# Will this change to a Trainium2 kernel pass its check?

The kernel runs 3 model parts in a row (gemma270, modernb, openelm) on the 8 cores of one Trainium2 chip. It is written with Tile and Bass and kept as a source tree under src/, which a build step joins into one file. The check builds it, runs it in the instruction-level simulator with the race detector on, and compares the outputs with a reference. The source before the change passes.

## The change

~~~diff
--- a/src/modernb/attend.py
+++ b/src/modernb/attend.py
@@ -22,10 +22,9 @@
         if a >= len(self.score_banks):
             pe.wait_ge(self.sem["exp"], a - len(self.score_banks) + 1)
         out = self.score_banks[a % len(self.score_banks)][:, 0:512]
-        for part in range(2):
-            pick = core.tile(f"m.keys{part}")[:, :, a, :].rearrange("p r (j i) -> p j r i", i=16)
-            pe.matmul(out[:, cols(part, 256)], core.tile("m.q")[:, a].rearrange("p s n -> p (s n)"), pick, start=part == 0, stop=False, skip_group_check=True)
-        pe.matmul(out, core.tile("ident")[:], core.tile("m.mask")[:], start=False, stop=True, skip_group_check=True).then_inc(self.sem["scores"], 1)
+        pick = core.tile("m.keys")[:, :, a, :].rearrange("p r (j i) -> p j r i", i=16)
+        pe.matmul(out, core.tile("m.q")[:, a].rearrange("p s n -> p (s n)"), pick, start=True, stop=False)
+        pe.matmul(out, core.tile("ident")[:], core.tile("m.mask")[:], start=False, stop=True).then_inc(self.sem["scores"], 1)
     def top(self, a):
         v = self.core.nc.vector
         v.wait_ge(self.sem["scores"], a + 1)
@@ -67,7 +66,7 @@
             pe.wait_ge(self.sem["act_out"], a - 1)
             pe.wait_ge(self.sem["dve_out"], a - 1)
         for j in range(KEY_TILES):
-            done = pe.matmul(self.mix_banks[a % 2][:, 0:P], self.core.tile(f"m.vals{j // 2}")[:, j % 2, cols(a)], self.pt[a % 2][:, j, :], start=j == 0, stop=j == KEY_TILES - 1)
+            done = pe.matmul(self.mix_banks[a % 2][:, 0:P], self.core.tile("m.vals")[:, j, cols(a)], self.pt[a % 2][:, j, :], start=j == 0, stop=j == KEY_TILES - 1)
         done.then_inc(self.sem["mixed"], 1)
     def out(self, a, half):
         nc, rows = self.core.nc, slice(64 * half, 64 * half + 64)
@@ -76,7 +75,7 @@
         op(self.core.tile("m.mix")[rows, a, :], self.mix_banks[a % 2][rows, rows]).then_inc(self.sem[sem], 1)
     def run(self):
         core, sem = self.core, self.sem
-        tiles = [core.tile(t) for t in ("m.q", "m.keys0", "m.keys1", "m.mask", "m.vals0", "m.vals1", "m.mix", "ident")]
+        tiles = [core.tile(t) for t in ("m.q", "m.keys", "m.mask", "m.vals", "m.mix", "ident")]
         done = {(sem[k], PAIRS // 2 if k.endswith("copy") else PAIRS): [] for k in SIGNALS}
         work = [*self.score_banks, *self.turn_banks, *self.mix_banks, *self.p, *self.pt, self.tops, self.totals, self.invs]
         done[(sem["act_out"], PAIRS)] = done[(sem["dve_out"], PAIRS)] = tiles + work
--- a/src/modernb/config.py
+++ b/src/modernb/config.py
@@ -1,5 +1,4 @@
 TOKENS = 64
-HALF = 32
 DIM = 768
 DIM_TILES = 6
 PAIRS = 6
--- a/src/modernb/plan.py
+++ b/src/modernb/plan.py
@@ -1,10 +1,10 @@
 from src.common.arena import Buf
 from src.common.hw import BF16, F32, I32
 from src.common.stream import rows_of
-from src.modernb.config import DIM_TILES, HALF, HIDDEN_TILES, TOKENS
+from src.modernb.config import DIM_TILES, HIDDEN_TILES, TOKENS
 def buffers():
     n = TOKENS
-    b = [
+    return [
         Buf("m.turn_rows", [2, 4, 32], BF16, "late", "late", parts=n),
         Buf("m.turn_raw", [2, 32], BF16, "load", "late", parts=n),
         Buf("m.cos", [n], F32, "late", "m.qkv"),
@@ -15,23 +15,18 @@
         Buf("m.x", [DIM_TILES, n], BF16, "g1.postA", "m.out"),
         Buf("m.x1", [DIM_TILES, n], F32, "m.out", "m.ffn"),
         Buf("m.xb", [DIM_TILES, n], BF16, "m.out", "m.out"),
-        Buf("m.h", [DIM_TILES, n], BF16, "g1.postA", "m.qkv"),
-        Buf("m.q", [DIM_TILES, 2, n], BF16, "g1.postA", "m.att"),
+        Buf("m.h", [DIM_TILES, n], BF16, "m.qkv", "m.qkv"),
+        Buf("m.k", [DIM_TILES, n], BF16, "m.qkv", "m.att"),
+        Buf("m.v", [768], BF16, "m.qkv", "m.att", parts=n),
+        Buf("m.q", [DIM_TILES, 2, n], BF16, "m.qkv", "m.att"),
+        Buf("m.keys", [8, DIM_TILES, n], BF16, "g1.ffnB", "m.att"),
+        Buf("m.vals", [4, 768], BF16, "g1.ffnB", "m.att"),
         Buf("m.mix", [DIM_TILES, n], BF16, "m.att", "m.out"),
         Buf("m.h2", [DIM_TILES, n], BF16, "m.out", "m.ffn"),
         Buf("m.hid", [HIDDEN_TILES, n], BF16, "m.ffn", "m.ffn"),
         Buf("m.y", [DIM_TILES, n], BF16, "m.ffn", "end"),
         Buf("m.y_rows", [768], BF16, "m.ffn", "end", parts=n),
     ]
-    for part in range(2):
-        first = "m.qkv" if part else "g1.postA"
-        b += [
-            Buf(f"m.k{part}", [DIM_TILES, HALF], BF16, first, "m.att"),
-            Buf(f"m.v{part}", [768], BF16, first, "m.att", parts=HALF),
-            Buf(f"m.keys{part}", [8, DIM_TILES, HALF], BF16, "g1.attB", "m.att"),
-            Buf(f"m.vals{part}", [2, 768], BF16, "g1.attB", "m.att"),
-        ]
-    return b
 def weights(ins):
     w = lambda name: ins[f"modernb_{name}"][:, :]
     return [
--- a/src/modernb/qkv.py
+++ b/src/modernb/qkv.py
@@ -4,51 +4,48 @@
 from src.common.hw import ACT, ALU, BF16, F32, P
 from src.common.matmul import chain, cols, project
 from src.common.order import as_written
-from src.modernb.config import DIM_TILES, G_A, HALF, TOKENS
+from src.modernb.config import DIM_TILES, G_A, TOKENS
 from src.modernb.norm import layer_norm
-def cut_of(part):
-    return slice(part * HALF, (part + 1) * HALF)
-def exchange(core, part):
-    return Exchange(core, [core.tile(f"m.{t}{part}") for t in ("keys", "vals")], 2)
+def exchange(core):
+    return Exchange(core, [core.tile("m.keys"), core.tile("m.vals")], 2)
 def take(core, g, engine):
     last = min(g.first + g.size, 2 * TOKENS)
     src = core.tile("g.x" + g.tag)[:, :, 0 : last - g.first].rearrange("p k (i s) -> p k i s", s=2)[:, :, :, 1]
     dst = core.tile("m.x")[:, :, g.first // 2 : last // 2]
     engine.tensor_copy(dst[:, 0:5, :], src)
     engine.tensor_copy(dst[:, 5, :], src[:, 0, :])
-def turned(core, banks, weight, h, part, scale):
+def turned(core, banks, weight, h, scale):
     nc = core.nc
-    shape = [P, DIM_TILES, HALF]
-    ps = view(core.arena.bank(banks[0], [DIM_TILES * HALF]), DIM_TILES, HALF)
+    shape = [P, DIM_TILES, TOKENS]
+    ps = view(core.arena.bank(banks[0], [DIM_TILES * TOKENS]), DIM_TILES, TOKENS)
     for o in range(DIM_TILES):
         project(core, ps[:, o, :], weight, cols(o), h, DIM_TILES)
     x = core.tmp("m_raw", shape, BF16)
     nc.scalar.activation(x[:], ps, ACT.Copy, scale=scale)
     a, b = core.tmp("work_a", shape, F32), core.tmp("work_b", shape, F32)
-    spread = lambda t: core.tile(t)[:, cut_of(part)].unsqueeze(1).to_broadcast(shape)
+    spread = lambda t: core.tile(t)[:].unsqueeze(1).to_broadcast(shape)
     nc.vector.tensor_tensor(a[:], x[:], spread("m.cos"), ALU.mult)
     ps, done = rope.rotated(core, banks[1], x[:].rearrange("p k n -> p (k n)"))
-    nc.vector.tensor_tensor(b[:], ps.rearrange("p (k n) -> p k n", n=HALF), spread("m.sin"), ALU.mult)
+    nc.vector.tensor_tensor(b[:], ps.rearrange("p (k n) -> p k n", n=TOKENS), spread("m.sin"), ALU.mult)
     return a, b, done
-def keys_values(core, part, ex, banks, gap):
+def keys_values(core, ex, banks):
     nc, w = core.nc, core.stream
-    x, h = (core.tile(t)[:, :, cut_of(part)] for t in ("m.x", "m.h"))
-    k, v, keys, vals = (core.tile(f"m.{t}{part}") for t in ("k", "v", "keys", "vals"))
+    x, h, k, v, keys, vals = (core.tile("m." + t) for t in ("x", "h", "k", "v", "keys", "vals"))
     with as_written(core, "PE"):
-        layer_norm(core, h, x, x, G_A, banks[0:2], gap)
-        a, b, _ = turned(core, banks[1:3], w["m.w_k"], h, part, 1.0)
+        layer_norm(core, h[:], x[:], x[:], G_A, banks[0:2])
+        a, b, _ = turned(core, banks[1:3], w["m.w_k"], h, 1.0)
         nc.vector.tensor_tensor(k[:], a[:], b[:], ALU.add)
         ex.gather(keys[:].rearrange("p r k n -> p r (k n)"), k[:].rearrange("p k n -> p (k n)"), "R p f -> S p R f", keys)
         for half in range(2):
             ps, out = core.arena.bank(banks[half], [384]), slice(384 * half, 384 * half + 384)
-            chain(core, ps[0:HALF, 0:384], [(h[:, d, :], w["m.w_v"][:, d, out]) for d in range(DIM_TILES)])
-            nc.scalar.copy(v[:, out], ps[0:HALF, 0:384])
+            chain(core, ps[0:TOKENS, 0:384], [(h[:, d, :], w["m.w_v"][:, d, out]) for d in range(DIM_TILES)])
+            nc.scalar.copy(v[:, out], ps[0:TOKENS, 0:384])
         ex.gather(vals[:], v[:], "R (j i) e -> S (R i) j e", vals, i=16)
-def queries(core, part, banks):
+def queries(core, banks):
     with as_written(core, "PE"):
-        a, b, matmul = turned(core, banks, core.stream["m.w_q"], core.tile("m.h")[:, :, cut_of(part)], part, 0.125)
+        a, b, matmul = turned(core, banks, core.stream["m.w_q"], core.tile("m.h"), 0.125)
     for head in range(2):
         rows = slice(64 * head, 64 * head + 64)
-        done = core.nc.vector.tensor_tensor(core.tile("m.q")[rows, :, head, cut_of(part)], a[rows], b[rows], ALU.add)
+        done = core.nc.vector.tensor_tensor(core.tile("m.q")[rows, :, head, :], a[rows], b[rows], ALU.add)
     return matmul, done
 
--- a/src/schedule.py
+++ b/src/schedule.py
@@ -110,15 +110,11 @@
         g_attend.attend(core, 1, B)
         m_qkv.take(core, A, core.nc.gpsimd)
         core.nc.gpsimd.memset(core.tile("m.q")[:], 0.0)
-        ex = m_qkv.exchange(core, 0)
-        m_qkv.keys_values(core, 0, ex, (3, 3, 3), gap=0)
-        ex.close()
         g_project.project_out(core, 1, B)
-        _, done = m_qkv.queries(core, 0, (3, 3))
         g_output.send(core, A, (3, 3))
-    ex = m_qkv.exchange(core, 1)
+    ex = m_qkv.exchange(core)
     core.stream.release("g1.w_o")
-    ffn = Ffn(core, 1, B, [done])
+    ffn = Ffn(core, 1, B)
     core.stream.release(*g_plan.gated_weights(1))
     with behind(core, *ffn.end):
         ffn.add()
@@ -127,15 +123,15 @@
 def modernb(core, ex):
     weights = o_plan.weights(core.ins)
     core.stream.queue(weights[:1])
-    m_qkv.keys_values(core, 1, ex, (6, 5, 4), gap=1600)
+    m_qkv.keys_values(core, ex, (6, 5, 4))
     ex.close()
-    last = m_qkv.queries(core, 1, (6, 5))
+    last = m_qkv.queries(core, (6, 5))
     core.stream.release("m.w_k", "m.w_v", "m.w_q")
     with behind(core, *last):
         for n in range(5):
             o_cache.key_columns(core, n)
     core.stream.release("o.k_past")
-    core.stream.hold(core.tile("m.keys1"), core.tile("m.vals1"))
+    core.stream.hold(core.tile("m.keys"), core.tile("m.vals"))
     core.stream.queue([*weights[1:3], *o_plan.cache(core)[1:], *weights[3:]])
     m_attend.attend(core)
     m_project.project_out(core)
~~~

## Review

The change merges the two-part ModernBERT exchange into one, opened before Ffn(core, 1, B), with its keys and values computed in modernb. What does src/schedule.py show about the order of phases around modernb?

~~~text
$ cat -n src/schedule.py | sed -n '1,80p'
1	from src.common import consts, core as core_module
2	from src.common.arena import Arena, Buf
3	from src.common.hw import BF16, F32
4	from src.common.order import as_written, behind
5	from src.common.stream import Stream
6	from src.gemma270 import attend as g_attend, config as g_config, load as g_load, output as g_output, plan as g_plan, project as g_project, qkv as g_qkv
7	from src.gemma270.config import A, B
8	from src.gemma270.ffn import Ffn
9	from src.modernb import attend as m_attend, config as m_config, ffn as m_ffn, load as m_load, output as m_output, plan as m_plan, project as m_project, qkv as m_qkv
10	from src.openelm import attend as o_attend, cache as o_cache, config as o_config, ffn as o_ffn, output as o_output, plan as o_plan, project as o_project, qkv as o_qkv
11	STAGES = ["load"] + g_plan.STAGES[:2] + ["late"] + g_plan.STAGES[2:]
12	STAGES += ["o.cache", "m.qkv", "m.att", "m.out", "m.ffn", "o.qkv", "o.att", "o.out", "o.ffn", "end"]
13	def buffers():
14	    shared = [
15	        Buf("tables", [132], F32, "load", "late"),
16	        Buf("gain_rows", [128], BF16, "load", "load", parts=18),
17	        Buf("gain_rows2", [128], BF16, "load", "late", parts=70),
18	        Buf("gains", [88], F32, "load", "end"),
19	        Buf("ident", [128], BF16, "load", "end"),
20	        Buf("ones", [128], BF16, "load", "end"),
21	        Buf("zeros", [512], BF16, "load", "end"),
22	        Buf("head_ones", [128], BF16, "load", "end"),
23	        Buf("turn", [128], BF16, "late", "end"),
24	        Buf("owner", [4], BF16, "late", "end"),
25	        Buf("mine", [8], F32, "load", "end"),
26	        Buf("where", [2], F32, "load", "late"),
27	        Buf("eps", [8], F32, "load", "end"),
28	    ]
29	    return shared + g_plan.buffers() + m_plan.buffers() + o_plan.buffers()
30	def scale_gains(core, parts):
31	    g = core.tile("gains")
32	    for first, count, scale, shift in parts:
33	        consts.affine(core, g[:, first : first + count], g[:, first : first + count], scale, shift)
34	def begin(core):
35	    core.act.want("Exp")
36	    consts.make(core)
37	    g_load.key_positions(core)
38	    x, turn = g_load.loads(core)
39	    stream, nc = core.stream, core.nc
40	    gains = core.tile("gain_rows"), core.tile("gain_rows2")
41	    stream.aside(nc.scalar, "gains", gains[0], consts.gain_pieces(0, g_config.early_gains(core.ins)))
42	    rows = g_config.late_gains(core.ins) + m_config.gain_rows(core.ins) + o_config.gain_rows(core.ins)
43	    stream.aside(nc.scalar, "late_gains", gains[1], consts.gain_pieces(18, rows))
44	    consts.where(core)
45	    for name, load in (("angles", m_load.loads(core)), ("tables", consts.table_load(core)), ("mine", consts.mine_load(core))):
46	        stream.aside(nc.gpsimd, name, *load)
47	    weights = g_plan.weights(core.ins, 0)
48	    stream.queue([x, weights[0], turn, *weights[1:]])
49	    g_load.x_to_columns(core)
50	    consts.gain_columns(core, gains[0], 0, 18)
51	    root = 640.0**0.5
52	    scale_gains(core, [(g_config.G_A, 10, root, root), (g_config.G_KN, 4, 16.0, 0.0)])
53	    g_load.turns_to_columns(core)
54	def late_gains(core):
55	    consts.gain_columns(core, core.tile("gain_rows2"), 18, 88)
56	    root = 640.0**0.5
57	    scale_gains(core, [(g_config.G_A2, 30, root, root), (m_config.G_A, 24, 768.0**0.5, 0.0), (o_config.G_M, 12, 1536.0**0.5, 0.0), (o_config.G_KN, 1, 8.0, 0.0)])
58	def late_tables(core):
59	    consts.unpack_tables(core)
60	    m_load.key_positions(core)
61	    m_load.to_columns(core)
62	    m_load.mask(core)
63	def gemma(core):
64	    ex = g_qkv.exchange(core, 0)
65	    g_qkv.tables(core, 0, "k")
66	    g_qkv.keys_values(core, 0, A, ex)
67	    sent, matmul = g_qkv.keys_values(core, 0, B, ex)
68	    ex.close()
69	    core.stream.queue([*g_plan.weights(core.ins, 1), *m_plan.weights(core.ins), o_plan.cache(core)[0]])
70	    g_qkv.tables(core, 0, "q")
71	    with behind(core, matmul), as_written(core, "PE"):
72	        _, turned = g_qkv.queries(core, 0, A)
73	        last = g_qkv.queries(core, 0, B)
74	    core.stream.release("g0.w_k", "g0.w_v", "g0.w_q")
75	    with behind(core, turned, sent):
76	        g_load.mask(core)
77	    with behind(core, *last, sent):
78	        late_gains(core)
79	        late_tables(core)
80	    return second_layer(core, *first_layer(core))
~~~

What do the lines of src/schedule.py from 80 on show about the calls around the moved exchange, the release of weights and the modernb phase that follows?

~~~text
$ cat -n src/schedule.py | sed -n '80,159p'
80	    return second_layer(core, *first_layer(core))
81	def first_layer(core):
82	    g_attend.attend(core, 0, A)
83	    g_project.project_out(core, 0, A)
84	    ffn = Ffn(core, 0, A)
85	    with behind(core, *ffn.end):
86	        ffn.add(warm=False)
87	        g_attend.attend(core, 0, B)
88	    ex = g_qkv.exchange(core, 1)
89	    g_qkv.tables(core, 1)
90	    g_qkv.keys_values(core, 1, A, ex, gap=0)
91	    g_project.project_out(core, 0, B)
92	    core.stream.release("g0.w_o")
93	    _, turned = g_qkv.queries(core, 1, A)
94	    ffn = Ffn(core, 0, B, [turned])
95	    core.stream.release(*g_plan.gated_weights(0))
96	    return ffn, ex
97	def second_layer(core, before, ex):
98	    with behind(core, *before.end):
99	        before.add(warm=False)
100	        g_attend.attend(core, 1, A)
101	    g_qkv.keys_values(core, 1, B, ex, gap=0)
102	    ex.close()
103	    g_project.project_out(core, 1, A, warm=False)
104	    core.stream.hold(core.tile("g1.keysB"), core.tile("g1.valsB"))
105	    _, turned = g_qkv.queries(core, 1, B)
106	    core.stream.release("g1.w_k", "g1.w_v", "g1.w_q")
107	    ffn = Ffn(core, 1, A, [turned])
108	    with behind(core, *ffn.end):
109	        ffn.add(warm=False)
110	        g_attend.attend(core, 1, B)
111	        m_qkv.take(core, A, core.nc.gpsimd)
112	        core.nc.gpsimd.memset(core.tile("m.q")[:], 0.0)
113	        ex = m_qkv.exchange(core, 0)
114	        m_qkv.keys_values(core, 0, ex, (3, 3, 3), gap=0)
115	        ex.close()
116	        g_project.project_out(core, 1, B)
117	        _, done = m_qkv.queries(core, 0, (3, 3))
118	        g_output.send(core, A, (3, 3))
119	    ex = m_qkv.exchange(core, 1)
120	    core.stream.release("g1.w_o")
121	    ffn = Ffn(core, 1, B, [done])
122	    core.stream.release(*g_plan.gated_weights(1))
123	    with behind(core, *ffn.end):
124	        ffn.add()
125	        m_qkv.take(core, B, core.nc.vector)
126	    return ex
127	def modernb(core, ex):
128	    weights = o_plan.weights(core.ins)
129	    core.stream.queue(weights[:1])
130	    m_qkv.keys_values(core, 1, ex, (6, 5, 4), gap=1600)
131	    ex.close()
132	    last = m_qkv.queries(core, 1, (6, 5))
133	    core.stream.release("m.w_k", "m.w_v", "m.w_q")
134	    with behind(core, *last):
135	        for n in range(5):
136	            o_cache.key_columns(core, n)
137	    core.stream.release("o.k_past")
138	    core.stream.hold(core.tile("m.keys1"), core.tile("m.vals1"))
139	    core.stream.queue([*weights[1:3], *o_plan.cache(core)[1:], *weights[3:]])
140	    m_attend.attend(core)
141	    m_project.project_out(core)
142	    g_output.send(core, B, (5, 6))
143	    core.stream.release("m.w_o")
144	    o_cache.value_rows(core)
145	    core.stream.release("o.v_past")
146	    m_ffn.ffn(core)
147	    core.stream.release("m.w_gate", "m.w_up", "m.w_down")
148	def openelm(core):
149	    o_qkv.take(core)
150	    values = o_qkv.values(core, o_qkv.qkv(core))
151	    core.nc.gpsimd.memset(core.tile("o.q")[:], 0.0)
152	    o_qkv.place(core)
153	    for copy in values:
154	        core.nc.scalar.copy(*copy)
155	    o_attend.attend(core)
156	    core.nc.vector.memset(core.tile("o.parts")[:], 0.0)
157	    o_project.project_out(core)
158	    m_output.send(core)
159	    o_ffn.ffn(core)
~~~

src/schedule.py line 112, which the change leaves alone, clears m.q before the Ffn of layer 1, tile B, at line 121, while the change begins the m.q lifetime at m.qkv. How does src/common/arena.py place a Buf and separate lifetimes?

~~~text
$ cat -n src/common/arena.py | sed -n '1,80p'
1	from src.common.hw import BANK_BYTES, BANK_F32, BF16, F32, P, width
2	SBUF_BYTES = 207 * 1024
3	SCRATCH_BYTES = 27 * 1024 + 512
4	class Buf:
5	    def __init__(self, name, shape, dtype, first, last, parts=P):
6	        self.name, self.shape, self.dtype, self.first, self.last, self.parts = name, list(shape), dtype, first, last, parts
7	        size = width(dtype)
8	        for n in shape:
9	            size *= n
10	        self.bytes = -(-size // 32) * 32
11	        self.offset = None
12	def lay_out(bufs, stages):
13	    order = {s: i for i, s in enumerate(stages)}
14	    top, done = 0, []
15	    for b in sorted(bufs, key=lambda b: -b.bytes):
16	        lo, hi = order[b.first], order[b.last]
17	        assert lo <= hi, b.name
18	        near = sorted((d for d in done if order[d.first] <= hi and order[d.last] >= lo), key=lambda d: d.offset)
19	        at = 0
20	        for d in near:
21	            if at + b.bytes <= d.offset:
22	                break
23	            at = max(at, d.offset + d.bytes)
24	        b.offset = at
25	        done.append(b)
26	        top = max(top, at + b.bytes)
27	    return top
28	class Arena:
29	    def __init__(self, tc, stack, bufs, stages):
30	        self.bufs = {b.name: b for b in bufs}
31	        assert len(self.bufs) == len(bufs)
32	        self.fixed = lay_out(bufs, stages)
33	        self.ring_bytes = (SBUF_BYTES - SCRATCH_BYTES - self.fixed) // 64 * 64
34	        assert self.ring_bytes > 0
35	        self.sbuf = stack.enter_context(tc.sbuf_pool(name="arena", bufs=1))
36	        self.psum = stack.enter_context(tc.psum_pool(name="banks", bufs=1))
37	        self.at = 0
38	        self.count = 0
39	        self.tiles = {}
40	    def tile(self, name):
41	        if name not in self.tiles:
42	            b = self.bufs[name]
43	            self.tiles[name] = self.sbuf.tile([b.parts, *b.shape], b.dtype, name=f"a_{b.name}", tag=f"a_{b.name}", offset=b.offset)
44	        return self.tiles[name]
45	    def chunk(self, name, shape, dtype=BF16, parts=P):
46	        at, self.at = self.last_chunk = self.next_chunk(shape, dtype)
47	        return self.sbuf.tile([parts, *shape], dtype, name=f"w_{name}", tag=f"w_{name}", offset=self.fixed + at)
48	    def next_chunk(self, shape, dtype=BF16):
49	        size = width(dtype)
50	        for n in shape:
51	            size *= n
52	        size = -(-size // 64) * 64
53	        at = self.at if self.at + size <= self.ring_bytes else 0
54	        return at, at + size
55	    def bank(self, first, shape, dtype=F32, parts=P):
56	        size = width(dtype)
57	        for n in shape:
58	            size *= n
59	        banks = -(-size // BANK_BYTES)
60	        assert first + banks <= 8
61	        self.count += 1
62	        whole = self.psum.tile([P, banks * BANK_F32 * 4 // width(dtype)], dtype, name=f"b{first}_{self.count}", tag=f"b{first}_{self.count}", offset=first * BANK_BYTES)
63	        return whole
64	def view(tile, *dims, parts=P, start=0):
65	    n = 1
66	    for d in dims:
67	        n *= d
68	    flat = tile[0:parts, start : start + n]
69	    if len(dims) == 1:
70	        return flat
71	    names = "abcd"[: len(dims)]
72	    return flat.rearrange(f"p ({' '.join(names)}) -> p {' '.join(names)}", **dict(zip(names, dims)))
~~~

src/schedule.py lines 11 and 12 build the stage list from the STAGES of src/gemma270/plan.py. Which stages and which lifetimes does src/gemma270/plan.py declare for the tiles that are live up to g1.ffnB?

~~~text
$ cat -n src/gemma270/plan.py | sed -n '1,80p'
1	from src.common.arena import Buf
2	from src.common.hw import BF16, F32, I32
3	from src.common.stream import rows_of
4	from src.gemma270.config import A, DIM_TILES, GROUPS, HIDDEN_TILES, LAYERS, TOKENS
5	STAGES = ["g0.preA", "g0.preB", "g0.attA", "g0.outA", "g0.ffnA", "g0.attB", "g0.postA", "g1.preA", "g0.outB", "g0.ffnB"]
6	STAGES += ["g1.attA", "g1.preB", "g1.outA", "g1.ffnA", "g1.attB", "g1.postA", "g1.outB", "g1.send", "g1.ffnB", "g1.postB"]
7	def buffers():
8	    n = TOKENS
9	    b = [
10	        Buf("g.x_rows", [2, 640], BF16, "load", "load", parts=80),
11	        Buf("g.turn_rows", [2, 2, 128], BF16, "load", "load", parts=80),
12	        Buf("g.cos", [n], F32, "load", "g1.preA"),
13	        Buf("g.sin", [n], F32, "load", "g1.preA"),
14	        Buf("g.key_pos", [256], I32, "load", "g0.preB"),
15	        Buf("g.mask", [256], BF16, "g0.preB", "g1.attB"),
16	    ]
17	    for g in GROUPS:
18	        b.append(Buf("g.x" + g.tag, [DIM_TILES, g.size], F32, "load", "g1.send" if g is A else "m.out"))
19	        first = "g1.send" if g is A else "m.out"
20	        b.append(Buf("g.y" + g.tag, [DIM_TILES, g.size], BF16, first, first))
21	        b.append(Buf("g.y_rows" + g.tag, [2, 640], BF16, first, "end", parts=g.size // 2))
22	    for i in range(LAYERS):
23	        for kind in ("qc", "qs", "kc", "ks"):
24	            b.append(Buf(f"g{i}.{kind}", [2, n], F32, f"g{i}.preA" if i == 0 else "g0.postA", f"g{i}.preB"))
25	        for g in GROUPS:
26	            s, t, m = f"g{i}.", g.tag, g.size
27	            early = "load" if i == 0 else "g0.ffnA"
28	            end = "attB" if g is A else "ffnB"
29	            b += [
30	                Buf(s + "h" + t, [DIM_TILES, m], BF16, s + "pre" + t, s + "pre" + ("B" if i == 0 else t)),
31	                Buf(s + "k" + t, [2, m], BF16, s + "pre" + t, s + "att" + t),
32	                Buf(s + "v" + t, [256], BF16, s + "pre" + t, s + "att" + t, parts=m),
33	                Buf(s + "q" + t, [2, g.blocks, 4, 32], BF16, s + "pre" + t, s + "att" + t),
34	                Buf(s + "qsq" + t, [2, g.blocks, 4, 32], BF16, s + "pre" + t, s + "att" + t),
35	                Buf(s + "rq" + t, [g.blocks], F32, s + "att" + t, s + "att" + t),
36	                Buf(s + "keys" + t, [8, 2, m], BF16, early, s + "attB"),
37	                Buf(s + "vals" + t, [g.key_tiles, 256], BF16, early, s + "attB"),
38	                Buf(s + "mix" + t, [2, 4, m], BF16, s + "att" + t, s + "out" + t),
39	                Buf(s + "h2" + t, [DIM_TILES, m], BF16, s + "out" + t, s + end),
40	                Buf(s + "r2" + t, [m], F32, s + "out" + t, s + end),
41	                Buf(s + "eps2" + t, [m], F32, s + "out" + t, f"g{i}.postA" if g is A else "g1.postB" if i else "g1.preB"),
42	                Buf(s + "hid" + t, [HIDDEN_TILES, m], BF16, s + "ffn" + t, s + end),
43	            ]
44	    return b
45	def weights(ins, i):
46	    w = lambda name: ins[f"gemma270_{name}"][i]
47	    s = f"g{i}."
48	    loads = [
49	        (s + "w_k", rows_of(w("w_k"), 5), [5, 256]),
50	        (s + "w_v", rows_of(w("w_v"), 5), [5, 256]),
51	        (s + "w_q", rows_of(w("w_q"), 5), [5, 1024]),
52	        (s + "w_o", rows_of(w("w_o"), 8), [8, 640]),
53	    ]
54	    for c in range(4):
55	        cols = slice(512 * c, 512 * c + 512)
56	        loads.append((f"{s}w_gate{c}", rows_of(w("w_gate")[:, cols], 5), [5, 512]))
57	        loads.append((f"{s}w_up{c}", rows_of(w("w_up")[:, cols], 5), [5, 512]))
58	        loads.append((f"{s}w_down{c}", rows_of(w("w_down")[cols, :], 4), [4, 640]))
59	    return loads
60	def gated_weights(i):
61	    return [f"g{i}.w_{kind}{c}" for c in range(4) for kind in ("gate", "up", "down")]
~~~

src/common/arena.py lines 12 to 27 place each Buf by size inside its declared stages, and src/modernb/plan.py line 19 gave m.q the stage g1.postA, which the change moves to m.qkv. Which openelm tiles share the stages m.qkv and m.att?

~~~text
$ cat -n src/openelm/plan.py | sed -n '1,75p'
1	from src.common import tokens
2	from src.common.arena import Buf
3	from src.common.hw import BF16, F32
4	from src.common.stream import rows_of
5	from src.openelm.config import ALL_SEQS, COUPLES, DIM_TILES, PAST, ROWS, SEQS
6	def buffers():
7	    return [
8	        Buf("o.keys", [COUPLES, PAST + 1], BF16, "o.cache", "o.att"),
9	        Buf("o.vals", [COUPLES, 8, 128], BF16, "m.out", "o.att", parts=120),
10	        Buf("o.x", [6, SEQS], F32, "o.qkv", "o.out"),
11	        Buf("o.h", [DIM_TILES, SEQS], BF16, "o.qkv", "o.qkv"),
12	        Buf("o.qk", [8, SEQS], BF16, "o.qkv", "o.att"),
13	        Buf("o.q", [COUPLES * ROWS], BF16, "o.qkv", "o.att"),
14	        Buf("o.v", [256], BF16, "o.qkv", "o.att", parts=SEQS),
15	        Buf("o.p", [PAST + 1], BF16, "o.att", "o.att", parts=ROWS),
16	        Buf("o.pt", [8, ROWS], BF16, "o.att", "o.att", parts=120),
17	        Buf("o.pt_new", [ROWS], BF16, "o.att", "o.att", parts=SEQS),
18	        Buf("o.mix_x", [4, SEQS], BF16, "o.att", "o.out"),
19	        Buf("o.mix_y", [4, SEQS], BF16, "o.att", "o.out", parts=64),
20	        Buf("o.x2", [DIM_TILES * SEQS], F32, "o.out", "o.ffn"),
21	        Buf("o.h2", [DIM_TILES * SEQS], BF16, "o.out", "o.ffn"),
22	        Buf("o.x2_own", [DIM_TILES * ALL_SEQS], F32, "o.out", "o.ffn"),
23	        Buf("o.h2_all", [8, DIM_TILES * SEQS], BF16, "o.out", "o.ffn"),
24	        Buf("o.hid", [4, ALL_SEQS], BF16, "o.ffn", "o.ffn"),
25	        Buf("o.part", [DIM_TILES * ALL_SEQS], BF16, "o.ffn", "end"),
26	        Buf("o.parts", [8, DIM_TILES * ALL_SEQS], BF16, "o.out", "end"),
27	        Buf("o.y", [DIM_TILES, ALL_SEQS], BF16, "end", "end"),
28	        Buf("o.y_rows", [1536], BF16, "end", "end", parts=ALL_SEQS),
29	    ]
30	def cache(core):
31	    own = lambda n: tokens.own(core, core.ins[f"openelm_{n}"].rearrange("(c r) k (p j) e -> r p c k (j e)", r=8, j=8))
32	    return [(f"o.{n}", [((slice(0, 120), c), own(n)[:, c]) for c in range(3)], [3, 3, 512], 120) for n in ("k_past", "v_past")]
33	def weights(ins):
34	    w = lambda name: ins[f"openelm_{name}"][:, :]
35	    heads = w("w_o").rearrange("(k g e) n -> k e g n", k=3, g=4)
36	    down = w("w_down")
37	    low, high = slice(0, 64), slice(64, 128)
38	    return [
39	        ("o.w_q", rows_of(w("w_q"), 12), [12, 768]),
40	        ("o.w_k", rows_of(w("w_k"), 12), [12, 192]),
41	        ("o.w_v", rows_of(w("w_v"), 12), [12, 192]),
42	        ("o.w_ox", [((low,), heads[0]), ((high,), heads[1])], [4, 1536]),
43	        ("o.w_oy", [((low,), heads[2])], [4, 1536]),
44	        ("o.w_gate", rows_of(w("w_gate"), 12), [12, 448]),
45	        ("o.w_up", rows_of(w("w_up"), 12), [12, 448]),
46	        ("o.w_down", [((slice(0, 128), slice(0, 3)), rows_of(down[0:384], 3)), ((low, 3), down[384:448])], [4, 1536]),
47	    ]
~~~

src/common/arena.py line 43 gives the tile of each Buf an explicit offset. Which pages of docs/ speak of overlap, release or explicit offsets of tiles?

~~~text
$ grep -rnE 'offset=|overlap|released|release' docs
(library or docs, not printed)
~~~

A page in docs/trainium-docs/programming-models/02-tile.md at lines 48 to 61 describes tiles placed by hand. What rule does it give for a tile written early and read after another tile took its bytes?

~~~text
$ cat -n docs/trainium-docs/programming-models/02-tile.md | sed -n '44,84p'
(library or docs, not printed)
~~~

src/schedule.py lines 121 and 123 build Ffn with a list of instructions and put work behind its end. What does src/gemma270/ffn.py do with that list and which banks and tiles does it use?

~~~text
$ cat -n src/gemma270/ffn.py | sed -n '1,60p'
1	from src.common.gated import Step
2	from src.common.hw import ACT
3	from src.common.matmul import cols
4	from src.gemma270.config import DIM_TILES, G_M2, HIDDEN_BANKS, HIDDEN_TILES
5	from src.gemma270.project import add_normed, output_bank
6	class Ffn:
7	    def __init__(self, core, i, g, behind=()):
8	        self.core, self.i, self.g = core, i, g
9	        self.bank, self.acc, self.sums = output_bank(core, g)
10	        s, step = f"g{i}.", g.hidden_step
11	        h, hid, r = (core.tile(s + t + g.tag) for t in ("h2", "hid", "r2"))
12	        steps = [self.step(range(t, t + step), h, hid) for t in range(0, HIDDEN_TILES, step)]
13	        self.end = core.gated.run(f"{s}ffn{g.tag}", steps, g.size, HIDDEN_BANKS, hid, ACT.Gelu_apprx_tanh, [h, r, self.bank], r, behind)
14	    def step(self, tiles, h, hid):
15	        c, s, w = tiles[0] // 4, f"g{self.i}.", self.core.stream
16	        gate, up, down = (w[f"{s}w_{kind}{c}"] for kind in ("gate", "up", "down"))
17	        projections = [[[(x[:, k, cols(f % 4)], h[:, k, :]) for k in range(DIM_TILES)] for x in (gate, up)] for f in tiles]
18	        downs = [[(self.acc[:, o, :], down[:, f % 4, cols(o)], hid[:, f, :]) for o in range(DIM_TILES)] for f in tiles]
19	        return Step([(f, 128) for f in tiles], projections, [gate, up], downs, [down])
20	    def add(self, **how):
21	        plus = self.core.tile(f"g{self.i}.eps2{self.g.tag}")
22	        add_normed(self.core, self.g, self.acc, self.sums, self.end[0], G_M2 + 5 * self.i, plus, **how)
~~~

The manual page says that Tile holds back the first write to a tile placed with offset= until any tile already written on those bytes has been used for the last time, so the new place of m.q matters. Which sizes, blocks and key tiles does src/gemma270/config.py give for groups A and B?

~~~text
$ cat -n src/gemma270/config.py | sed -n '1,30p'
1	LAYERS = 2
2	DIM_TILES = 5
3	DIM = 640
4	HEADS = 4
5	HEAD = 256
6	HIDDEN_TILES = 16
7	EPS = 1e-6
8	TOKENS = 160
9	class Group:
10	    def __init__(self, tag, first, size, hidden_step, **banks):
11	        self.tag, self.first, self.size = tag, first, size
12	        self.cols = slice(first, first + size)
13	        self.blocks = size // 32
14	        self.first_block = first // 32
15	        self.key_tiles = size // 16
16	        self.hidden_step = hidden_step
17	        self.score_banks, self.turn_banks, self.mix_bank = banks["scores"], banks["turn"], banks["mix"]
18	        self.out_bank, self.sum_bank, self.query_banks = banks["out"], banks["sums"], banks["queries"]
19	A = Group("A", 0, 64, 4, scores=(4, 5), turn=(0, 1), mix=6, out=3, sums=3, queries=(6,))
20	B = Group("B", 64, 96, 2, scores=(4, 5, 6, 7), turn=(0, 1), mix=2, out=2, sums=1, queries=(6, 2))
21	GROUPS = (A, B)
22	HIDDEN_BANKS = (0, 1, 7)
23	KEY_BANK, VALUE_BANK = 4, 5
24	G_A, G_QN, G_KN, G_A2, G_M, G_M2 = 0, 10, 14, 18, 28, 38
25	def gain_row(ins, name, first, count):
26	    return ins[f"gemma270_{name}"].rearrange("l (k p) -> (l k) p", p=128), first, count, 1
27	def early_gains(ins):
28	    return [gain_row(ins, *x) for x in (("g_a", G_A, 10), ("g_kn", G_KN, 4), ("g_qn", G_QN, 4))]
29	def late_gains(ins):
30	    return [gain_row(ins, *x) for x in (("g_a2", G_A2, 10), ("g_m", G_M, 10), ("g_m2", G_M2, 10))]
~~~

src/openelm/plan.py line 8 starts o.keys at o.cache, a stage before m.qkv. Which values of COUPLES, PAST, SEQS, ROWS and ALL_SEQS fix the sizes of the openelm tiles that compete for offsets?

~~~text
$ cat -n src/openelm/config.py | sed -n '1,30p'
1	SEQS = 3
2	DIM = 1536
3	DIM_TILES = 12
4	HALF_TILES = 6
5	HEAD = 64
6	EPS = 1e-6
7	PAST = 960
8	SLOTS = 8
9	KEY_PARTS = 120
10	COUPLES = 5
11	ROWS = 36
12	HIDDEN = (128, 128, 128, 64)
13	ALL_SEQS = 24
14	G_A, G_M, G_QN, G_KN, COS, SIN = 60, 72, 84, 85, 86, 87
15	def gain_rows(ins):
16	    rows = [(ins[f"openelm_{n}"].rearrange("(k p) -> k p", p=128), first, 12, 1) for n, first in (("g_a", G_A), ("g_m", G_M))]
17	    rows += [(ins[f"openelm_{n}"].rearrange("(k p) -> k p", k=1), first, 1, 2) for n, first in (("g_qn", G_QN), ("g_kn", G_KN))]
18	    rows += [(ins[f"openelm_{n}"][:, :], first, 1, 4) for n, first in (("cos", COS), ("sin", SIN))]
19	    return rows
~~~

With sizes from the plans and lay_out, m.q lands at 7680 to 9216 and g1.hidB at 6144 to 9216, since the new stages 23 to 24 and 20 do not meet. src/gemma270/ffn.py line 13 passes hid to core.gated.run. Which engine writes hid in the loop of src/common/gated.py that multiplies into it?

~~~text
$ cat -n src/common/gated.py | sed -n '76,110p'
76	    def multiply(self, steps, views, gates, acts, hid, r):
77	        v = self.core.nc.vector
78	        for t in range(len(steps) + 1):
79	            if r is not None and t < len(steps):
80	                s = steps[t]
81	                v.wait_ge(self.full, t + 1)
82	                if t >= 2:
83	                    v.wait_ge(self.active, t - 1)
84	                k, n = len(s.tiles), views[t][0].shape[2]
85	                v.tensor_tensor(gates[t % 2][:, 0:k, :], views[t][0], r[:].unsqueeze(1).to_broadcast([P, k, n]), ALU.mult).then_inc(self.scaled, 1)
86	            if t:
87	                s = steps[t - 1]
88	                v.wait_ge(self.active, t)
89	                for cut, m in s.groups():
90	                    f = s.tiles[cut.start][0]
91	                    op = v.tensor_tensor(hid[0:m, f : f + cut.stop - cut.start, :], acts[(t - 1) % 2][0:m, cut, :], views[t - 1][1][0:m, cut, :], ALU.mult)
92	                op.then_inc(self.hidden, 1)
~~~

src/modernb/qkv.py line 38 passes gap to layer_norm, and the change drops that argument. Does src/modernb/norm.py give gap a default, or does the call fail while the kernel is built?

~~~text
$ cat -n src/modernb/norm.py | sed -n '1,40p'
1	from src.common import norms
2	from src.common.hw import ALU, F32, P
3	from src.modernb.config import DIM, DIM_TILES, EPS
4	def layer_norm(core, out, x, xb, first_gain, banks, gap=1600):
5	    n = x.shape[2]
6	    shape = [P, DIM_TILES, n]
7	    sums = core.arena.bank(banks[0], [n])[:, 0:n]
8	    core.warm.fill(norms.column_sums(core, sums, xb, DIM_TILES), gap)
9	    c = core.tmp("work_b", shape, F32)
10	    core.nc.vector.scalar_tensor_tensor(c[:], sums.unsqueeze(1).to_broadcast(shape), -1.0 / DIM, x, ALU.mult, ALU.add)
11	    sums = core.arena.bank(banks[1], [n])[:, 0:n]
12	    norms.rms_scale(core, out, c, core.gain_block(first_gain, DIM_TILES, n), sums, DIM, EPS, gap)
~~~

src/modernb/norm.py line 4 shows gap defaults to 1600, so that call holds, and src/modernb/attend.py line 82 ends m.q with the last counts of act_out and dve_out. Left open: ring_bytes with the new fixed top, and the library's code for offset waits, of which only the manual was read. Does the build stop with a cycle over m.q and g1.hidB?

## Verdict

1. The change begins m.q at m.qkv instead of g1.postA, but the memset at src/schedule.py line 112 stays before Ffn(core, 1, B) at line 121.
2. Before, lifetimes g1.postA to m.att and g1.ffnB met, so lay_out (src/common/arena.py lines 16 to 23) kept m.q and g1.hidB apart.
3. Now they do not meet. o.keys lies at 10240, m.keys at 0, m.vals at 19872. g1.hidB (16*96*2 = 3072) lies at 6144 to 9216, m.v (1536) at 6144 to 7680, m.q (6*2*64*2 = 1536) at 7680 to 9216, inside g1.hidB.
4. For tiles placed with offset=, as those of the arena are, the Tile manual makes the first write to a tile wait for the last use of tiles written earlier on its bytes. The multiply at src/common/gated.py line 91 writes hid, so it waits for m.q, whose last use is src/modernb/attend.py lines 27 and 82. That needs the queries, m.h, m.x of tile B (line 125) and ffn.add (line 124), which needs g1.hidB: a cycle.
5. m.keys and m.vals start at g1.ffnB, where line 119 opens their exchange; src/modernb/norm.py line 4 gives gap a default; key order j, r, i matches the halves. These hold.
6. Open: ring_bytes with the new top, scratch with doubled work tiles, and the dropped order on done. The cycle weighs most: likely "Deadlock detected!" in the build.

Forecast: deadlock.

## The check

~~~text
tile_stack_gemma270_modernb_openelm.py: 44 modules, 1645 lines
E   concourse.bass_interp.DeadlockException: Deadlock detected!
E   Tile act_4116 (needed by I-5734, InstRemoteWaitInc from src/common/gated.py:24) is waiting for a slot of tag 'act' (without tag= or offset=, a tile's tag is its name) of pool 'scratch' (bufs=2); all of that tag's slots are held by act_2964, act_2965.
E   Tile a_g1.hidB_2960 (needed by I-5633, InstRemoteWaitInc from src/common/gated.py:24) is waiting for a slot of tag 'a_g1.hidB' (without tag= or offset=, a tile's tag is its name) of pool 'arena' (bufs=1); live tiles on the bytes of that tag's free slots: a_m.q_2684.
E   Tile a_m.hid_4111 (needed by I-5729, InstRemoteWaitInc from src/common/gated.py:24) is waiting for a slot of tag 'a_m.hid' (without tag= or offset=, a tile's tag is its name) of pool 'arena' (bufs=1); live tiles on the bytes of that tag's free slots: a_g.xB_269.
E   Tile w_o.k_past_3306 (needed by I-5650, InstRemoteWaitInc from src/common/stream.py:21) is waiting for a slot of tag 'w_o.k_past' (without tag= or offset=, a tile's tag is its name) of pool 'arena' (bufs=1); live tiles on the bytes of that tag's free slots: w_g1.w_gate0_464, w_g1.w_up0_469.
E   Tile w_o.w_q_3342 (needed by I-5655, InstRemoteWaitInc from src/common/stream.py:21) is waiting for a slot of tag 'w_o.w_q' (without tag= or offset=, a tile's tag is its name) of pool 'arena' (bufs=1); live tiles on the bytes of that tag's free slots: w_g1.w_down0_474, w_g1.w_gate1_479, w_g1.w_up0_469, w_g1.w_up1_484.
E   Tile w_o.w_k_3588 (needed by I-5662, InstRemoteWaitInc from src/common/stream.py:21) is waiting for a slot of tag 'w_o.w_k' (without tag= or offset=, a tile's tag is its name) of pool 'arena' (bufs=1); live tiles on the bytes of that tag's free slots: w_g1.w_down1_489, w_g1.w_up1_484.
E   Tile w_o.w_v_3594 (needed by I-5667, InstRemoteWaitInc from src/common/stream.py:21) is waiting for a slot of tag 'w_o.w_v' (without tag= or offset=, a tile's tag is its name) of pool 'arena' (bufs=1); live tiles on the bytes of that tag's free slots: w_g1.w_gate2_617.
E   Tile w_o.v_past_3599 (needed by I-5672, InstRemoteWaitInc from src/common/stream.py:21) is waiting for a slot of tag 'w_o.v_past' (without tag= or offset=, a tile's tag is its name) of pool 'arena' (bufs=1); live tiles on the bytes of that tag's free slots: w_g1.w_down2_627, w_g1.w_gate2_617, w_g1.w_up2_622.
E   Tile w_o.w_ox_3606 (needed by I-5677, InstRemoteWaitInc from src/common/stream.py:21) is waiting for a slot of tag 'w_o.w_ox' (without tag= or offset=, a tile's tag is its name) of pool 'arena' (bufs=1); live tiles on the bytes of that tag's free slots: w_g1.w_down2_627, w_g1.w_down3_1870, w_g1.w_gate3_1461, w_g1.w_up3_1466.
E   Tile w_o.w_oy_3616 (needed by I-5682, InstRemoteWaitInc from src/common/stream.py:21) is waiting for a slot of tag 'w_o.w_oy' (without tag= or offset=, a tile's tag is its name) of pool 'arena' (bufs=1); live tiles on the bytes of that tag's free slots: w_g1.w_down3_1870, w_m.w_k_1875.
E   Tile w_o.w_gate_3623 (needed by I-5687, InstRemoteWaitInc from src/common/stream.py:21) is waiting for a slot of tag 'w_o.w_gate' (without tag= or offset=, a tile's tag is its name) of pool 'arena' (bufs=1); live tiles on the bytes of that tag's free slots: w_m.w_k_1875, w_m.w_v_1880.
E   Tile w_o.w_up_4096 (needed by I-5720, InstRemoteWaitInc from src/common/stream.py:21) is waiting for a slot of tag 'w_o.w_up' (without tag= or offset=, a tile's tag is its name) of pool 'arena' (bufs=1); live tiles on the bytes of that tag's free slots: w_m.w_o_1890, w_m.w_q_1885.
E   Tile w_o.w_down_4317 (needed by I-5744, InstRemoteWaitInc from src/common/stream.py:21) is waiting for a slot of tag 'w_o.w_down' (without tag= or offset=, a tile's tag is its name) of pool 'arena' (bufs=1); live tiles on the bytes of that tag's free slots: w_m.w_gate_1895, w_m.w_o_1890.
E   Tile b3_151_4113 (needed by I-5731, InstRemoteWaitInc from src/common/gated.py:24) is waiting for a slot of tag 'b3_151' (without tag= or offset=, a tile's tag is its name) of pool 'banks' (bufs=1); live tiles on the bytes of that tag's free slots: b3_140_3633.
E   Tile b0_135_3628 (needed by I-5698, InstRemoteWaitInc from src/modernb/attend.py:84) is waiting for a slot of tag 'b0_135' (without tag= or offset=, a tile's tag is its name) of pool 'banks' (bufs=1); live tiles on the bytes of that tag's free slots: b0_114_2961.
E   Tile b2_137_3630 (needed by I-5700, InstRemoteWaitInc from src/modernb/attend.py:84) is waiting for a slot of tag 'b2_137' (without tag= or offset=, a tile's tag is its name) of pool 'banks' (bufs=1); live tiles on the bytes of that tag's free slots: b2_113_2959.
E   If the tiles on a line above must be live at the same time, raise bufs= for their tag or give some of them another tag.
E   If tiles on the same bytes must be live at the same time, give one of them other bytes, for example with offset= or a larger ring window.
Core 0 deadlocked waiting for tile slot act_4116 (space=SB, bytes=65536, tag=Some("act_scratch_101")) in I-5734
Core 0 deadlocked waiting for tile slot a_g1.hidB_2960 (space=SB, bytes=393216, tag=Some("a_g1.hidB_arena_95")) in I-5633
Core 0 deadlocked waiting for tile slot a_m.hid_4111 (space=SB, bytes=147456, tag=Some("a_m.hid_arena_95")) in I-5729
Core 0 deadlocked waiting for tile slot w_o.k_past_3306 (space=SB, bytes=1179648, tag=Some("w_o.k_past_arena_95")) in I-5650
Core 0 deadlocked waiting for tile slot w_o.w_q_3342 (space=SB, bytes=2359296, tag=Some("w_o.w_q_arena_95")) in I-5655
Core 0 deadlocked waiting for tile slot w_o.w_k_3588 (space=SB, bytes=589824, tag=Some("w_o.w_k_arena_95")) in I-5662
Core 0 deadlocked waiting for tile slot w_o.w_v_3594 (space=SB, bytes=589824, tag=Some("w_o.w_v_arena_95")) in I-5667
Core 0 deadlocked waiting for tile slot w_o.v_past_3599 (space=SB, bytes=1179648, tag=Some("w_o.v_past_arena_95")) in I-5672
Core 0 deadlocked waiting for tile slot w_o.w_ox_3606 (space=SB, bytes=1572864, tag=Some("w_o.w_ox_arena_95")) in I-5677
Core 0 deadlocked waiting for tile slot w_o.w_oy_3616 (space=SB, bytes=1572864, tag=Some("w_o.w_oy_arena_95")) in I-5682
Core 0 deadlocked waiting for tile slot w_o.w_gate_3623 (space=SB, bytes=1376256, tag=Some("w_o.w_gate_arena_95")) in I-5687
Core 0 deadlocked waiting for tile slot w_o.w_up_4096 (space=SB, bytes=1376256, tag=Some("w_o.w_up_arena_95")) in I-5720
Core 0 deadlocked waiting for tile slot w_o.w_down_4317 (space=SB, bytes=1572864, tag=Some("w_o.w_down_arena_95")) in I-5744
Core 0 deadlocked waiting for tile slot b3_151_4113 (space=PSUM, bytes=262144, tag=Some("b3_151_banks_98")) in I-5731
Core 0 deadlocked waiting for tile slot b0_135_3628 (space=PSUM, bytes=262144, tag=Some("b0_135_banks_98")) in I-5698
Core 0 deadlocked waiting for tile slot b2_137_3630 (space=PSUM, bytes=262144, tag=Some("b2_137_banks_98")) in I-5700
(cores stuck: [0]; every core's waits and its program are in check.log)
1 failed
~~~

## Finding the cause

The output names a_m.q_2684 as live on the bytes a_g1.hidB_2960 needs, so the memset at src/schedule.py line 112 holds bytes the later Ffn needs. Which lines of src/ issue work on gpsimd?

~~~text
$ grep -rnE 'gpsimd|Pool' src
src/modernb/output.py:13:    store = lambda: nc.gpsimd.dma_start(out=core.outs[1][:, :], in_=whole[:, :])
src/modernb/load.py:17:    core.nc.gpsimd.iota(core.tile("m.key_pos")[:], [[128, 4], [1, 8], [8, 16]], base=0, channel_multiplier=0)
src/schedule.py:46:        stream.aside(nc.gpsimd, name, *load)
src/schedule.py:111:        m_qkv.take(core, A, core.nc.gpsimd)
src/schedule.py:112:        core.nc.gpsimd.memset(core.tile("m.q")[:], 0.0)
src/schedule.py:147:    core.nc.gpsimd.memset(core.tile("o.q")[:], 0.0)
src/common/to_first.py:12:        for arm in tc.SwitchCoreId([mybir.EngineType.Pool], n=NODE):
src/common/core.py:8:        self.pool_pid = tc.nc.gpsimd.partition_id()
src/common/order.py:11:    names = {"PE": mybir.EngineType.PE, "DVE": mybir.EngineType.DVE, "ACT": mybir.EngineType.Activation, "Pool": mybir.EngineType.Pool, "SP": mybir.EngineType.SP}
src/common/consts.py:28:    nc.gpsimd.memset(ident[:], 1.0)
src/common/consts.py:29:    nc.gpsimd.affine_select(ident[:], ident[:], [[-1, P]], ALU.is_equal, 0.0, base=0, channel_multiplier=1)
src/common/consts.py:38:    core.nc.gpsimd.dma_start(out=core.tile("where")[:], in_=tokens.own(core, table[:, :, :], core.pool_pid))
src/gemma270/output.py:8:    nc.gpsimd.tensor_copy(y[:], core.tile("g.x" + g.tag)[:])
src/gemma270/output.py:18:    store = lambda: nc.gpsimd.dma_start(out=out, in_=whole[:, :])
src/gemma270/load.py:29:    core.nc.gpsimd.iota(core.tile("g.key_pos")[:], [[128, 2], [2, 8], [16, 8], [1, 2]], base=0, channel_multiplier=0)
~~~

The output says that a_g1.hidB waits on a_m.q and lists the other tiles that wait for a slot. What does check.log print on the instructions that hold or need m.q?

~~~text
$ grep -rnE 'm\.q_|hidB_|keysB|schedule.py:11[0-9]' check.log
9668:Core 0 deadlocked waiting for tile slot a_g1.hidB_2960 (space=SB, bytes=393216, tag=Some("a_g1.hidB_arena_95")) in instruction I-5633
10736:I-1596:  PE Matmult out=[sym_ap(b2_64_1523)] in=[sym_ap(a_g0.hidB_1524), sym_ap(w_g0.w_down0_209)] start_tensor_calc=True stop_tensor_calc=False tile_size=(128, 128) tile_position=(0, 0)  layer=timed_kernel
10737:I-1597:  PE Matmult out=[sym_ap(b2_64_1523)] in=[sym_ap(a_g0.hidB_1524), sym_ap(w_g0.w_down0_209)] start_tensor_calc=False stop_tensor_calc=False tile_size=(128, 128) tile_position=(0, 0)  layer=timed_kernel
10738:I-1598:  PE Matmult out=[sym_ap(b2_64_1523)] in=[sym_ap(a_g0.hidB_1524), sym_ap(w_g0.w_down0_209)] start_tensor_calc=False stop_tensor_calc=False tile_size=(128, 128) tile_position=(0, 0)  layer=timed_kernel
10739:I-1599:  PE Matmult out=[sym_ap(b2_64_1523)] in=[sym_ap(a_g0.hidB_1524), sym_ap(w_g0.w_down0_209)] start_tensor_calc=False stop_tensor_calc=False tile_size=(128, 128) tile_position=(0, 0)  layer=timed_kernel
10740:I-1600:  PE Matmult out=[sym_ap(b2_64_1523)] in=[sym_ap(a_g0.hidB_1524), sym_ap(w_g0.w_down0_209)] start_tensor_calc=False stop_tensor_calc=False tile_size=(128, 128) tile_position=(0, 0)  layer=timed_kernel
10741:I-1601:  PE Matmult out=[sym_ap(b2_64_1523)] in=[sym_ap(a_g0.hidB_1524), sym_ap(w_g0.w_down0_209)] start_tensor_calc=False stop_tensor_calc=False tile_size=(128, 128) tile_position=(0, 0)  layer=timed_kernel
10742:I-1602:  PE Matmult out=[sym_ap(b2_64_1523)] in=[sym_ap(a_g0.hidB_1524), sym_ap(w_g0.w_down0_209)] start_tensor_calc=False stop_tensor_calc=False tile_size=(128, 128) tile_position=(0, 0)  layer=timed_kernel
10743:I-1603:  PE Matmult out=[sym_ap(b2_64_1523)] in=[sym_ap(a_g0.hidB_1524), sym_ap(w_g0.w_down0_209)] start_tensor_calc=False stop_tensor_calc=False tile_size=(128, 128) tile_position=(0, 0)  layer=timed_kernel
10744:I-1604:  PE Matmult out=[sym_ap(b2_64_1523)] in=[sym_ap(a_g0.hidB_1524), sym_ap(w_g0.w_down0_209)] start_tensor_calc=False stop_tensor_calc=False tile_size=(128, 128) tile_position=(0, 0)  layer=timed_kernel
10745:I-1605:  PE Matmult out=[sym_ap(b2_64_1523)] in=[sym_ap(a_g0.hidB_1524), sym_ap(w_g0.w_down0_209)] start_tensor_calc=False stop_tensor_calc=False tile_size=(128, 128) tile_position=(0, 0)  update:S[gated_down]++1 layer=timed_kernel
10768:I-1628:  PE Matmult out=[sym_ap(b2_64_1523)] in=[sym_ap(a_g0.hidB_1524), sym_ap(w_g0.w_down0_209)] start_tensor_calc=False stop_tensor_calc=False tile_size=(128, 128) tile_position=(0, 0)  layer=timed_kernel
10769:I-1629:  PE Matmult out=[sym_ap(b2_64_1523)] in=[sym_ap(a_g0.hidB_1524), sym_ap(w_g0.w_down0_209)] start_tensor_calc=False stop_tensor_calc=False tile_size=(128, 128) tile_position=(0, 0)  layer=timed_kernel
10770:I-1630:  PE Matmult out=[sym_ap(b2_64_1523)] in=[sym_ap(a_g0.hidB_1524), sym_ap(w_g0.w_down0_209)] start_tensor_calc=False stop_tensor_calc=False tile_size=(128, 128) tile_position=(0, 0)  layer=timed_kernel
[cut]
~~~

The grep of src/ lists the o.q memset at src/schedule.py:147, where the source before the change had it at line 151, so the changed kernel is now in src/ and line numbers moved. Where do the memset and the first lines of modernb stand in the changed file?

~~~text
$ cat -n src/schedule.py | sed -n '105,145p'
105	    _, turned = g_qkv.queries(core, 1, B)
106	    core.stream.release("g1.w_k", "g1.w_v", "g1.w_q")
107	    ffn = Ffn(core, 1, A, [turned])
108	    with behind(core, *ffn.end):
109	        ffn.add(warm=False)
110	        g_attend.attend(core, 1, B)
111	        m_qkv.take(core, A, core.nc.gpsimd)
112	        core.nc.gpsimd.memset(core.tile("m.q")[:], 0.0)
113	        g_project.project_out(core, 1, B)
114	        g_output.send(core, A, (3, 3))
115	    ex = m_qkv.exchange(core)
116	    core.stream.release("g1.w_o")
117	    ffn = Ffn(core, 1, B)
118	    core.stream.release(*g_plan.gated_weights(1))
119	    with behind(core, *ffn.end):
120	        ffn.add()
121	        m_qkv.take(core, B, core.nc.vector)
122	    return ex
123	def modernb(core, ex):
124	    weights = o_plan.weights(core.ins)
125	    core.stream.queue(weights[:1])
126	    m_qkv.keys_values(core, ex, (6, 5, 4))
127	    ex.close()
128	    last = m_qkv.queries(core, (6, 5))
129	    core.stream.release("m.w_k", "m.w_v", "m.w_q")
130	    with behind(core, *last):
131	        for n in range(5):
132	            o_cache.key_columns(core, n)
133	    core.stream.release("o.k_past")
134	    core.stream.hold(core.tile("m.keys"), core.tile("m.vals"))
135	    core.stream.queue([*weights[1:3], *o_plan.cache(core)[1:], *weights[3:]])
136	    m_attend.attend(core)
137	    m_project.project_out(core)
138	    g_output.send(core, B, (5, 6))
139	    core.stream.release("m.w_o")
140	    o_cache.value_rows(core)
141	    core.stream.release("o.v_past")
142	    m_ffn.ffn(core)
143	    core.stream.release("m.w_gate", "m.w_up", "m.w_down")
144	def openelm(core):
145	    o_qkv.take(core)
~~~

The src/ grep showed gpsimd work at listed lines, and no line of that list alone decides whether a Pool memset suits an open exchange; check.log line 9668 shows a_g1.hidB_2960 waiting for its slot in I-5633. Which lines in lib/concourse/tile.py describe wait_inc and gpsimd inside a collective?

~~~text
$ grep -rnE 'def (wait_inc|collective)\b|def wait_inc|class .*Collective|gpsimd|Pool engine|last_trigger' lib/concourse/tile.py
(library or docs, not printed)
~~~

The grep pointed to lib/concourse/tile.py line 603 for the collective's context class and line 727 for wait_inc, and to gpsimd triggers.

~~~text
$ cat -n lib/concourse/tile.py | sed -n '603,680p'
(library or docs, not printed)
~~~

Does the docstring of wait_inc list a Pool memset besides later accesses of the acquired buffers?

~~~text
$ cat -n lib/concourse/tile.py | sed -n '727,800p'
(library or docs, not printed)
~~~

The docstring of wait_inc names no separate rule for a Pool memset. Whether the ring window leads to another deadlock stays open, since the build stopped at this one. Does the kernel pass when the m.q memset follows the Ffn of tile B?

The message says that a_g1.hidB_2960 waits because a_m.q_2684 is live on its bytes. The change moved the first stage of m.q in src/modernb/plan.py from g1.postA to m.qkv, so lay_out could put it inside g1.hidB (by the sizes, 7680 to 9216 within 6144 to 9216). The memset at src/schedule.py line 112 still writes m.q before Ffn(core, 1, B) at line 117. From that write m.q is live until the attention section, so hid cannot be written. The attention needs the queries, these need m.h and m.x, and m_qkv.take at line 121 needs ffn.add at line 120, which needs that hid. The other listed tiles, such as a_m.hid behind a_g.xB and some openelm weights behind g1 weights, likely wait downstream of this cycle.

~~~diff
--- a/src/schedule.py
+++ b/src/schedule.py
@@ -109,7 +109,6 @@
         ffn.add(warm=False)
         g_attend.attend(core, 1, B)
         m_qkv.take(core, A, core.nc.gpsimd)
-        core.nc.gpsimd.memset(core.tile("m.q")[:], 0.0)
         g_project.project_out(core, 1, B)
         g_output.send(core, A, (3, 3))
     ex = m_qkv.exchange(core)
@@ -123,6 +122,7 @@
 def modernb(core, ex):
     weights = o_plan.weights(core.ins)
     core.stream.queue(weights[:1])
+    core.nc.gpsimd.memset(core.tile("m.q")[:], 0.0)
     m_qkv.keys_values(core, ex, (6, 5, 4))
     ex.close()
     last = m_qkv.queries(core, (6, 5))
~~~

The build likely gets past g1.hidB, since the m.q memset now waits for the last use of g1.hidB instead of the reverse, and the kernel likely passes. The least certain parts are the ring window and the order of work that the dropped list on Ffn used to fix.

~~~text
tile_stack_gemma270_modernb_openelm.py: 44 modules, 1645 lines
Relative error of output 0 in the simulator: 5.274e-03
Relative error of output 1 in the simulator: 6.055e-03
Relative error of output 2 in the simulator: 6.588e-03
1 passed
~~~

The fix was run again with one part left out at a time (lines of the changed kernel):
- src/schedule.py:112: needed; without it: E   concourse.bass_interp.DeadlockException: Deadlock detected!
- src/schedule.py:126: needed; without it: E   concourse.bass_interp.WorkerFailure: Worker process crashed during simulation: 1 (exit code 1), 2 (exit code 1), 3 (exit code 1), 4 (exit code 1), 5 (exit code 1), 6 (exit code 1), 7 (exit code 1)

## Why

The change starts the lifetime of m.q in src/modernb/plan.py at m.qkv instead of g1.postA, but src/schedule.py still clears m.q before Ffn(core, 1, B). The declared stages of m.q and g1.hidB no longer meet, so lay_out could give both the same bytes. The build printed a_g1.hidB_2960, needed at src/common/gated.py:24, waiting with a_m.q_2684 live on its bytes. The attention that ends m.q needs m.x of tile B, taken after ffn.add, which needs g1.hidB: a cycle. With the memset moved into modernb the check passed; keeping the early memset too brought a deadlock back. No run restored g1.postA alone. In these runs, clearing m.q before that Ffn held with its lifetime declared from g1.postA and failed with it declared from m.qkv, where clearing it only in modernb held.

Read before the verdict: src/schedule.py:1-80, src/schedule.py:80-159, src/common/arena.py:1-80, src/gemma270/plan.py:1-80, src/openelm/plan.py:1-75, docs/trainium-docs/programming-models/02-tile.md:44-84, src/gemma270/ffn.py:1-60, src/gemma270/config.py:1-30, src/openelm/config.py:1-30, src/common/gated.py:76-110, src/modernb/norm.py:1-40.
